# Will this change to a Trainium2 kernel pass its check?

The kernel runs 3 model parts in a row (pe, gru, lumina) on the 8 cores of one Trainium2 chip. It is written with Tile and Bass and kept as a source tree under src/, which a build step joins into one file. The check builds it, runs it in the instruction-level simulator with the race detector on, and compares the outputs with a reference. The source before the change passes.

## The change

~~~diff
--- a/src/common/banks.py
+++ b/src/common/banks.py
@@ -11,12 +11,12 @@
     ("score", (3, 4, 5), "att", "att", ("max_first",)),
     ("out", (6, 7), "att", "att", ()),
     ("own", (1, 2), "att", "att", ("max", "max_first")),
-    ("mod", (0,), "att", "att", ("max",)),
     ("wo", (0, 1, 2, 3), "wo", "wo", ()),
     ("norm_b", (0, 1), "wo", "wo", ("wo",)),
     ("wo_b", (6,), "wo", "wo", ()),
     ("norm", (4, 5), "wo", "wo", ()),
     ("warm_wo", (3,), "wo", "wo", ("wo",)),
+    ("mod", (7,), "wo", "wo", ()),
     ("up", (0, 1, 2, 3, 6, 7, 4, 5), "up", "up", ()),
     ("down", (0, 1, 2, 3), "down", "down", ()),
     ("rows0", (4, 7), "gru_out", "gru_out", ()),
@@ -34,7 +34,6 @@
     ("warm_in", (3,), "l_in", "l_in", ()),
     ("pack", (0, 1, 2), "l_qkv", "l_qkv", ()),
     ("mean", (3, 4), "l_qkv", "l_qkv", ()),
-    ("rows0_last", (5,), "l_qkv", "l_qkv", ()),
     ("l_v", (6, 7), "l_qkv", "l_qkv", ()),
     ("l_score", (0, 1, 2), "l_att", "l_att", ()),
     ("l_max", (3, 4, 5), "l_att", "l_att", ()),
@@ -47,6 +46,8 @@
     ("rows1_early", (2,), "l_wo", "l_wo", ("part",)),
     ("l_norm", (3, 4), "l_wo", "l_wo", ()),
     ("warm_wo2", (5,), "l_wo", "l_wo", ()),
+    ("down_late", (5,), "l_wo", "l_wo", ("warm_wo2",)),
+    ("rows0_late", (6,), "l_wo", "l_wo", ("part",)),
     ("gate", (0, 2), "l_ff", "l_ff", ()),
     ("gated", (1, 6), "l_ff", "l_ff", ()),
     ("part2", (3, 4, 5, 7), "l_down", "l_down", ()),
--- a/src/lumina/layer.py
+++ b/src/lumina/layer.py
@@ -16,6 +16,6 @@
     mixed = attention.run(k, turns, v, early.seed, early.make)
     early.keep()
     output.partials(k, mixed)
-def middle(k, x, idle):
-    return output.finish(k, x, idle)
+def middle(k, x, idle, fill):
+    return output.finish(k, x, idle, fill)
 
--- a/src/lumina/output.py
+++ b/src/lumina/output.py
@@ -24,7 +24,7 @@
         mark = k.pe.mark(product(m, 1))
         spreads.append(reduce.spread(k, m, banks_of(m), mark))
         reduce.send(k, "att", spreads, "nall")
-def finish(k, x_mark, idle):
+def finish(k, x_mark, idle, fill):
     nc, sb = k.nc, k.sb
     idle()
     k.dve.after(k.dve, x_mark)
@@ -41,9 +41,10 @@
         k, x2_mark, sb.l_x2[:, :, :], sb.l_x2b[:, :, :], (k.dve, x2_mark - 1), sb.l_c[:, :, :], sb.l_sq2[:, :, :], sb.l_rstd[:, 1], sb.l_rstd[:, 0], KC, OWN, WIDTH,
         consts.eps(k, EPS), BANKS_NORM, sb.l_h2[:, :, :], sb.l_g2[:, :], mod.vector(k, SHIFT_M, 0, KC), PARTS, gather,
     )
-    for count in (3, 6):
-        next(steps)
-        warm(k, BANK_SPARE, count)
+    next(steps)
+    warm(k, BANK_SPARE, 3)
+    next(steps)
+    fill()
     norm.finish(steps)
     return x2_mark
 
--- a/src/lumina/plan.py
+++ b/src/lumina/plan.py
@@ -6,7 +6,7 @@
 ROWS = (
     ("l_w_qkv", W0, (P, 12, 576), BF, "down", "l_qkv"),
     ("l_w_o", W0 + 13824, (P, 2, 1536), BF, "down", "l_wo"),
-    ("l_w_mod", DN_TAIL_AT + 4096, (P, 12, 1152), BF, "start", "wo"),
+    ("l_w_mod", DN_TAIL_AT, (P, 12, 1152), BF, "start", "wo"),
     ("l_w_gate", W0 + 47616, (P, 12, 512), BF, "gru", "l_ff"),
     ("l_w_up", W0 + 59904, (P, 12, 512), BF, "gru", "l_ff"),
     ("l_w_down", W0 + 72192, (P, 4, 1536), BF, "gru", "l_down"),
@@ -69,7 +69,7 @@
 def trunk_use(rows):
     return [row[0] for row in rows if row[0] not in AFTER_TRUNK]
 HEADS_USE = ("k_mats", "k_minus", "pe_y0", "g_hT", "g_w_o", "g_b_o", "g_yT", "l_qa", "l_ka", "l_va", "l_m2", "l_PT", "l_lnr", "l_rl", "l_mix", "l_w_o", "l_send", "l_recv")
-MIDDLE_USE = ("k_mats", "k_eps", "pe_y0n", "g_yT", "g_y1", "l_mod", "l_g2", "l_recv", "l_x2", "l_xT", "l_x2b", "l_c", "l_sq2", "l_rstd", "l_h2", "l_h2all")
+MIDDLE_USE = ("k_mats", "k_eps", "v_cols", "w_dn_last", "pe_hid", "pe_x2", "pe_y0", "pe_y0n", "g_yT", "g_y1", "l_mod", "l_g2", "l_recv", "l_x2", "l_xT", "l_x2b", "l_c", "l_sq2", "l_rstd", "l_h2", "l_h2all")
 TAIL_USE = (
     "k_mats", "l_mod", "l_recv", "l_x2", "l_h2all", "l_w_gate", "l_w_up", "l_w_down", "l_sg", "l_hid", "l_send", "l_c2", "l_y", "l_yn",
 )
--- a/src/lumina/project.py
+++ b/src/lumina/project.py
@@ -50,7 +50,7 @@
 def angled(k, i, normed):
     sb = k.sb
     return rope.products(k, sb.l_qg[:, i], (k.dve, normed), sb.l_cosT[:, :], sb.l_sinT[:, :], sb.l_t1[:, i], sb.l_t2[:, i], None)
-def run(k, fold, tables, ones, beside):
+def run(k, fold, tables, ones):
     gains = [gain for gain, _ in packs(k)]
     k.dve.after(k.act, tables)
     k.act.after(k.pool, ones)
@@ -65,7 +65,6 @@
     marks[2] = angled(k, 2, head_norm(k, 2, raws[2], squares[2], gains[2]))
     turns[0] = turn(k, 0, marks[0])
     v = values(k, fold, 1)
-    beside()
     for i in (1, 2):
         turns[i] = turn(k, i, marks[i])
     return turns, v
--- a/src/pe/attention.py
+++ b/src/pe/attention.py
@@ -83,8 +83,6 @@
     if h == 1:
         k.pool.after(k.dve, s.divided[job])
         k.x.scatter(f"mix{j}", sb.pe_mixall[:, :, own : own + each], sb.pe_mix[:, :, own : own + each])
-        if j < 2:
-            k.x.arrived(k.pool, f"mix{j}")
 def begin(k, p, n):
     for which in range(2):
         p.turns[1, which].hold(k.pe)
--- a/src/pe/layer.py
+++ b/src/pe/layer.py
@@ -27,7 +27,7 @@
     projected, s = first.run(k, loads)
     for key in ("open", "h"):
         k.x.arrived(k.sp, key)
-    for key, out, in_ in (*lumina_load.mod_weights(k), *load.output_weights(k), *up, *down_last):
+    for key, out, in_ in (*lumina_load.mod_weights(k), *load.output_weights(k), *up):
         k.stream.push(key, out, in_)
     own, sent = [], k.x.so_far()
     def behind_projections():
@@ -38,21 +38,16 @@
             k.stream.push(key, out, in_, marks)
     def after_maxes():
         own.append(output.Own(k, loads.own, s.wide.read[s.wide.count - 1]))
-        def column(j):
-            k.pe.after(*s.narrow.read[s.narrow.count - 1])
-            k.mod = mod.columns(k, k.silu, (j,))
-        calls = [*(lambda j=j: column(j) for j in range(9)), lambda: own.append(mod.keep(k, k.mod))]
-        for i, call in enumerate(own[0].calls()):
-            calls.insert(2 * i, call)
-        return calls
+        return own[0].calls()
     attention.run(k, projected, s, behind_projections, after_maxes)
-    own, read = own
-    k.pe.after(k.dve, read)
+    columns = iter(range(9))
+    def fill(count):
+        k.mod = mod.columns(k, k.silu, [next(columns) for _ in range(count)])
+    h2 = output.run(k, own[0].mark, lambda count: warm(k, banks.of("warm_wo"), count), fill)
+    tables.use(k, tables.GELU)
+    mod.send(k, mod.keep(k, k.mod), h2)
     k.x.arrived(k.sp, "mix2")
-    k.stream.each(down_tail, 4, 1, [(k.pe, k.mod)])
-    h2 = output.run(k, own.mark, lambda count: warm(k, banks.of("warm_wo"), count))
-    tables.use(k, tables.GELU)
-    mod.send(k, read, h2)
+    k.stream.each([*down_tail, *down_last], 4, 1, [(k.pe, k.mod)])
     act, x2_mark = mlp.up(k, h2)
     tables.use(k, tables.GATES)
     for line in (k.act, k.dve):
@@ -63,5 +58,5 @@
     entry = gru_layer.Entry(k, gru_layer.small_loads(k, [(k.pe, k.wo_done)]))
     angles = lumina_layer.Angles(k)
     y = mlp.down(k, act, x2_mark, entry.chunk)
-    return y, lambda: mlp.last_product(k), entry, angles
+    return y, entry, angles
 
--- a/src/pe/mlp.py
+++ b/src/pe/mlp.py
@@ -1,9 +1,10 @@
 from src.common import banks, vectors
 from src.common.names import ACT, ALU, P
 from src.pe.config import HIDDEN, KC, OWN
-from src.pe.plan import DN_HEAD
+from src.pe.plan import DN_COLS, DN_HEAD
 HC = HIDDEN // P
-BANKS, BANKS_DOWN, BANK_LAST = banks.of("up"), banks.of("down"), banks.of("down_last")
+BANKS, BANKS_DOWN = banks.of("up"), banks.of("down")
+NOW = DN_COLS // P
 def up(k, ready):
     nc, sb = k.nc, k.sb
     act = {}
@@ -35,7 +36,7 @@
     nc, sb = k.nc, k.sb
     y = {}
     k.dve.after(k.dve, x2_mark)
-    for m in range(KC - 1):
+    for m in range(NOW):
         ps = sb.bank(BANKS_DOWN[m % 4])[:, 0:OWN]
         k.pe.after(k.act, act[24 + m % 4])
         k.pe.after(k.dve, y.get(m - 4))
@@ -50,12 +51,12 @@
         follow(m, y[m])
     k.down_done = k.pe.n
     return y
-def last_product(k):
-    ps = k.sb.bank(BANK_LAST)[:, 0:OWN]
+def late_chunk(k, y, m, bank):
+    ps, cols = k.sb.bank(bank)[:, 0:OWN], slice((m - NOW) * P, (m - NOW + 1) * P)
     k.stream.wait(k.pe, "w_dn_last")
     for j in range(HC):
-        inst = k.nc.tensor.matmul(ps, lhsT=k.sb.w_dn_last[:, j], rhs=k.sb.pe_hid[:, j], start=(j == 0), stop=(j == HC - 1))
-    return ps, k.pe.mark(inst)
+        inst = k.nc.tensor.matmul(ps, lhsT=k.sb.w_dn_last[:, j, cols], rhs=k.sb.pe_hid[:, j], start=(j == 0), stop=(j == HC - 1))
+    output_chunk(k, y, m, ps, k.pe.mark(inst))
 class RowsOf:
     def __init__(self, k, y, banks):
         self.k, self.y = k, y
@@ -72,12 +73,15 @@
         k.act.after(k.pe, self.turned)
         wide = k.act.mark(k.nc.scalar.copy(sb.pe_y0n[:, 0, cols], self.a[:, cols]))
         return wide, k.act.mark(k.nc.scalar.copy(sb.pe_y0n[0:32, 1, cols], self.b[:, cols]))
-def last_rows(k, y, bank):
-    nc, sb, m = k.nc, k.sb, KC - 1
-    a, b, cols = sb.bank_bf(bank)[:, 0:P], sb.bank_bf(bank)[0:32, P : 2 * P], slice(m * P, (m + 1) * P)
-    k.pe.after(k.dve, y[m])
-    nc.tensor.transpose(a, sb.pe_y0[:, m, 0:P], sb.k_ident[:, :])
-    k.act.after(k.pe, k.pe.mark(nc.tensor.transpose(b, sb.pe_y0[:, m, P:OWN], sb.k_ident[:, :])))
+def late_rows(k, y, bank):
+    nc, sb, n = k.nc, k.sb, (KC - NOW) * P
+    a, b, cols = sb.bank_bf(bank)[:, 0:n], sb.bank_bf(bank)[0:32, n : 2 * n], slice(NOW * P, KC * P)
+    for m in range(NOW, KC):
+        k.pe.after(k.dve, y[m])
+        at = slice((m - NOW) * P, (m - NOW + 1) * P)
+        nc.tensor.transpose(a[:, at], sb.pe_y0[:, m, 0:P], sb.k_ident[:, :])
+        inst = nc.tensor.transpose(b[:, at], sb.pe_y0[:, m, P:OWN], sb.k_ident[:, :])
+    k.act.after(k.pe, k.pe.mark(inst))
     wide = k.act.mark(nc.scalar.copy(sb.pe_y0n[:, 0, cols], a))
     return wide, k.act.mark(nc.scalar.copy(sb.pe_y0n[0:32, 1, cols], b))
 
--- a/src/pe/output.py
+++ b/src/pe/output.py
@@ -14,15 +14,16 @@
         k, nc, sb, half = self.k, self.k.nc, self.k.sb, i // 2
         ps = sb.bank_bf(BANKS_OWN[half])[:, 0 : 4 * OWN].rearrange("p (k t) -> p k t", k=4)
         for c in (2 * i, 2 * i + 1):
-            out = ps[:, c % 4, 0:P].rearrange("p (i b) -> p i b", i=8)
-            nc.tensor.transpose(out, sb.pe_xo[:, 0, c * P : (c + 1) * P], sb.k_ident.rearrange("p (b i) -> p i b", i=8))
+            nc.tensor.transpose(ps[:, c % 4, 0:P], sb.pe_xo[:, 0, c * P : (c + 1) * P], sb.k_ident[:, :])
             inst = nc.tensor.transpose(ps[:, c % 4, P:OWN], sb.pe_xo[:, 1, c * P : (c + 1) * P], sb.k_ident[:, 0:32])
         if i % 2:
             k.dve.after(k.pe, k.pe.mark(inst))
             k.dve.after(k.pool, k.cols)
             rows = slice(4 * half, 4 * half + 4)
-            bias = sb.v_bols[:, rows].unsqueeze(2).broadcast_to([P, 4, OWN])
-            self.mark = k.dve.mark(nc.vector.tensor_tensor(out=sb.pe_x2e[:, rows], in0=ps, in1=bias, op=ALU.add))
+            x, wide = sb.pe_x2e[:, rows], sb.v_bols[:, rows].unsqueeze(2)
+            by_block, bias = x[:, :, A].rearrange("p k (i b) -> p k i b", b=16), wide.unsqueeze(3).broadcast_to([P, 4, 8, 16])
+            nc.vector.tensor_tensor(out=by_block, in0=ps[:, :, A].rearrange("p k (b i) -> p k i b", i=8), in1=bias, op=ALU.add)
+            self.mark = k.dve.mark(nc.vector.tensor_tensor(out=x[:, :, B], in0=ps[:, :, B], in1=wide.broadcast_to([P, 4, OWN - P]), op=ALU.add))
 def first_tokens(k, x_mark):
     nc, sb = k.nc, k.sb
     for j in range(2):
@@ -59,7 +60,7 @@
     mark = k.dve.mark(nc.vector.tensor_add(x, t, x))
     k.act.after(k.dve, mark)
     return mark, (k.act, k.act.mark(nc.scalar.copy(sb.pe_x2b[:, :, B], x)))
-def run(k, x_mark, warm):
+def run(k, x_mark, warm, fill):
     sb, eps = k.sb, consts.eps(k, EPS)
     mark, parts = first_tokens(k, x_mark)
     (last_mark, rounded), ready = last_tokens(k), []
@@ -68,15 +69,18 @@
         eps, BANKS_NORM, sb.pe_h2[:, :, A], lambda i: vectors.col(k, "pe_g_m", i), lambda i: vectors.col(k, "pe_b_m", i),
     )
     next(first)
+    fill(3)
     last = norm.short_norm(
         k, last_mark, sb.pe_x2e[:, :, B], sb.pe_x2b[:, :, B], rounded, sb.pe_cb[:, :, :], sb.pe_sq[:, :, B], sb.pe_rstd[:, 1, B], sb.pe_rstd[:, 0, B], KC, OWN - P,
         WIDTH, eps, BANKS_NORM_B, sb.pe_h2[:, :, B], vectors.col(k, "pe_g_m", 0, KC), vectors.col(k, "pe_b_m", 0, KC), (slice(0, KC),), lambda i, m: ready.append((k.dve, m)),
     )
     next(last)
+    fill(1)
     next(first)
-    warm(3)
+    fill(3)
     next(last)
-    warm(5)
+    fill(2)
+    warm(9)
     marks = norm.finish(first)
     norm.finish(last)
     return [marks[0], marks[1], ready[-1]]
--- a/src/pe/plan.py
+++ b/src/pe/plan.py
@@ -1,15 +1,15 @@
 from src.common.names import BF, F32, P
 W_QKV, W_O, W_UP, W_DN, A0 = 4096, 10240, 26624, 92160, 157696
-DN_HEAD_AT, DN_TAIL_AT = W_DN + 8192, W_DN + 29696
-DN_HEAD, DN_COLS = 12, 7 * P
+DN_HEAD_AT, DN_TAIL_AT = W_DN + 16384, W_DN + 34816
+DN_HEAD, DN_COLS = 12, 6 * P
 ROWS = (
     ("w_qkv", W_QKV, (P, 3, 8, P), BF, "start", "qkv"),
     ("w_o", W_O, (P, 8, 1024), BF, "start", "wo"),
     ("w_up", W_UP, (P, 8, 8, 512), BF, "start", "up"),
-    ("w_dn_last", W_DN, (P, 32, P), BF, "start", "l_in"),
+    ("w_dn_last", W_DN, (P, 32, 2 * P), BF, "up", "l_wo"),
     ("w_dn", DN_HEAD_AT, (P, DN_HEAD, DN_COLS), BF, "att", "down"),
     ("w_dn_tail", DN_TAIL_AT, (P, 32 - DN_HEAD, DN_COLS), BF, "up", "down"),
-    ("pe_xo", DN_TAIL_AT, (P, 2, 1024), BF, "start", "att"),
+    ("pe_xo", W_DN, (P, 2, 1024), BF, "start", "att"),
     ("pe_hn", DN_HEAD_AT, (P, 3, 1024), BF, "start", "qkv"),
     ("pe_x", DN_HEAD_AT + 6144, (P, 2, 1024), BF, "start", "qkv"),
     ("pe_t2", DN_HEAD_AT + 10240, (P, 2, 512), BF, "start", "qkv"),
@@ -39,15 +39,15 @@
     ("pe_rl", A0 + 22720, (P, 512), F32, "att", "att"),
     ("pe_mix", A0 + 24768, (P, 8, 160), BF, "att", "wo"),
     ("pe_x2e", W_QKV, (P, 8, 160), F32, "att", "up"),
-    ("pe_x2", A0, (P, 8, 160), F32, "up", "l_in"),
+    ("pe_x2", A0, (P, 8, 160), F32, "up", "l_wo"),
     ("pe_x2b", A0 + 5120, (P, 8, 160), BF, "wo", "wo"),
     ("pe_c", A0 + 7680, (P, 8, 128), F32, "wo", "wo"),
     ("pe_cb", A0 + 11776, (P, 8, 32), F32, "wo", "wo"),
     ("pe_sq", A0 + 12800, (P, 8, 160), BF, "wo", "wo"),
     ("pe_h2", A0 + 15360, (P, 8, 160), BF, "wo", "up"),
     ("pe_rstd", A0 + 17920, (P, 2, 160), F32, "wo", "wo"),
-    ("pe_hid", A0 + 29184, (P, 32, 160), BF, "up", "l_in"),
-    ("pe_y0", A0 + 19200, (P, 8, 160), BF, "down", "l_att"),
+    ("pe_hid", A0 + 29184, (P, 32, 160), BF, "up", "l_wo"),
+    ("pe_y0", A0 + 19200, (P, 8, 160), BF, "down", "l_wo"),
     ("pe_y0n", A0 + 21760, (P, 2, 1024), BF, "down", "l_wo"),
 )
 
--- a/src/schedule.py
+++ b/src/schedule.py
@@ -15,51 +15,52 @@
         stages(k)
 def stages(k):
     sb = k.sb
-    y0, y0_last, y1 = Rows(k, "y0", 10, 896), Rows(k, "y0_last", 10, 128), Rows(k, "y1", 6, 768)
+    y0, y0_last, y1 = Rows(k, "y0", 10, 768), Rows(k, "y0_last", 10, 256), Rows(k, "y1", 6, 768)
     y2 = [Rows(k, "y2a", 2, 768), Rows(k, "y2b", 2, 768)]
     with passage(k, "trunk", plan.trunk_use(sb.rows), (), (y0, y1)):
-        y, last_product, entry, angles = pe.run(k)
+        y, entry, angles = pe.run(k)
         angles.spread(k)
         ones, folded, y0_rows = enter.blank(k), fold.Fold(k), mlp.RowsOf(k, y, banks.of("rows0"))
-        g, late = gru.run(k, entry, lambda: lumina.prefetch_late(k), folded, angles.make)
+        g, late = gru.run(k, entry, lambda: None, folded, angles.make)
         x, free = enter.norm_and_send(k, g, late, lambda: y0_rows.turn(range(3)))
         folded.scale()
         folded.weights()
         last = rows_of(k, sb.l_xT[:, 0:6], (k.dve, x), banks.of("rows1_late"), sb.g_y1[:, 1], k.act)
-        y0_rows.turn(range(3, 7))
-        wide, narrow = y0_rows.copy(slice(0, 896))
+        y0_rows.turn(range(3, 6))
+        wide, narrow = y0_rows.copy(slice(0, 768))
         for line, mark in free:
             k.pe.after(line, mark)
         project.seed(k, folded, (0,))
         k.pe.after(k.act, last)
-        mlp.output_chunk(k, y, 7, *last_product())
+        mlp.late_chunk(k, y, 7, banks.of("down_last"))
         k.pe.after(k.act, narrow)
         project.seed(k, folded, (1,))
         enter.blank_rows(k)
         k.x.arrived(k.pool, "nall")
-        wide_rows, narrow_rows = (0, sb.pe_y0n[:, 0, 0:896], (k.act, wide)), (8, sb.pe_y0n[0:32, 1, 0:896], (k.act, narrow))
+        wide_rows, narrow_rows = (0, sb.pe_y0n[:, 0, 0:768], (k.act, wide)), (8, sb.pe_y0n[0:32, 1, 0:768], (k.act, narrow))
         k.x.to_first([y0.pieces(k, wide_rows, narrow_rows), y1.pieces(k, (4, sb.g_y1[0:32, 1], (k.act, last)))])
-        marks = []
-        turns, v = project.run(k, folded, angles.mark, ones, lambda: marks.extend(mlp.last_rows(k, y, banks.of("rows0_last"))))
+        k.x.arrived(k.sp, "nall")
+        lumina.prefetch_late(k)
+        turns, v = project.run(k, folded, angles.mark, ones)
     early = gru.Early(k, g)
     with passage(k, "heads", plan.HEADS_USE):
         lumina.weigh_heads(k, turns, v, early)
-    def send_early():
-        mark = early.rows()
+    marks = []
+    def early_rows():
+        marks.append(early.rows())
         warm(k, banks.of("warm_wo2"), 2)
-        k.x.arrived(k.pool, "att1")
-        wide_rows, narrow_rows = (0, sb.pe_y0n[:, 0, 896:1024], (k.act, marks[0])), (8, sb.pe_y0n[0:32, 1, 896:1024], (k.act, marks[1]))
-        k.x.to_first([y1.pieces(k, (0, sb.g_y1[0:64, 0], mark)), y0_last.pieces(k, wide_rows, narrow_rows)])
     with passage(k, "middle", plan.MIDDLE_USE, (y0, y0_last, y1)):
-        x2 = lumina.middle(k, x, send_early)
+        x2 = lumina.middle(k, x, early_rows, lambda: mlp.late_chunk(k, y, 6, banks.of("down_late")))
+        wide, narrow = mlp.late_rows(k, y, banks.of("rows0_late"))
+        wide_rows, narrow_rows = (0, sb.pe_y0n[:, 0, 768:1024], (k.act, wide)), (8, sb.pe_y0n[0:32, 1, 768:1024], (k.act, narrow))
+        k.x.to_first([y1.pieces(k, (0, sb.g_y1[0:64, 0], marks[0])), y0_last.pieces(k, wide_rows, narrow_rows)])
         for out in (y0, y0_last, y1):
             out.arrived(k, k.sp)
         k.x.arrived(k.sp, "h2b")
-        warm(k, banks.of("warm_wo2"), 6)
         tables.use(k, tables.SILU)
     k.core = k.nc.partition_id()
-    y0.store(k, k.outs[0], slice(0, 896))
-    y0_last.store(k, k.outs[0], slice(896, 1024))
+    y0.store(k, k.outs[0], slice(0, 768))
+    y0_last.store(k, k.outs[0], slice(768, 1024))
     y1.store(k, k.outs[1])
     with passage(k, "tail", plan.TAIL_USE, y2[:1], y2[1:]):
         mlp_of_lumina.run(k, x2, lambda part, rows, ready: k.x.to_first([y2[part].pieces(k, (0, rows, ready))]))
~~~

## Review

The change moves pe_xo, l_w_mod and the mod bank, splits the down projection at six chunks, and drops three arrived waits. In which order does src/pe/layer.py push weight loads and wait for exchanges?

~~~text
$ cat -n src/pe/layer.py | sed -n '1,66p'
1	from src.common import banks, consts, tables, vectors
2	from src.common.lines import Batch
3	from src.common.warm import warm
4	from src.gru import layer as gru_layer
5	from src.lumina import layer as lumina_layer
6	from src.lumina import load as lumina_load
7	from src.lumina import mod
8	from src.pe import attention, first, load, mlp, output
9	class Loads:
10	    def __init__(self, k):
11	        tc = k.tc
12	        self.early, self.late, self.consts, self.minus, self.qkv = (Batch(tc, n) for n in ("early", "late", "consts", "minus", "qkv"))
13	        self.angles, self.cond, self.own = (Batch(tc, n) for n in ("angles", "cond", "own"))
14	        self.x = [Batch(tc, f"x{t}") for t in range(3)]
15	def start(k):
16	    loads = Loads(k)
17	    k.x.open(k.pool, k.sb.x_open)
18	    consts.load(k, loads.consts)
19	    vectors.load_early(k, loads.early)
20	    tables.use(k, tables.GATES)
21	    load.x_and_weights(k, loads)
22	    return loads
23	def run(k):
24	    nc, sb = k.nc, k.sb
25	    loads = start(k)
26	    up, (down, down_tail, down_last) = load.up_weights(k), load.down_weights(k)
27	    projected, s = first.run(k, loads)
28	    for key in ("open", "h"):
29	        k.x.arrived(k.sp, key)
30	    for key, out, in_ in (*lumina_load.mod_weights(k), *load.output_weights(k), *up, *down_last):
31	        k.stream.push(key, out, in_)
32	    own, sent = [], k.x.so_far()
33	    def behind_projections():
34	        k.x.departed(k.pool, sent)
35	        k.sp.after(k.pool, k.pool.mark(nc.gpsimd.nop()))
36	        marks = [*projected.read.values(), *((k.pe, turn.turned) for turn in projected.turns.values())]
37	        for key, out, in_ in down:
38	            k.stream.push(key, out, in_, marks)
39	    def after_maxes():
40	        own.append(output.Own(k, loads.own, s.wide.read[s.wide.count - 1]))
41	        def column(j):
42	            k.pe.after(*s.narrow.read[s.narrow.count - 1])
43	            k.mod = mod.columns(k, k.silu, (j,))
44	        calls = [*(lambda j=j: column(j) for j in range(9)), lambda: own.append(mod.keep(k, k.mod))]
45	        for i, call in enumerate(own[0].calls()):
46	            calls.insert(2 * i, call)
47	        return calls
48	    attention.run(k, projected, s, behind_projections, after_maxes)
49	    own, read = own
50	    k.pe.after(k.dve, read)
51	    k.x.arrived(k.sp, "mix2")
52	    k.stream.each(down_tail, 4, 1, [(k.pe, k.mod)])
53	    h2 = output.run(k, own.mark, lambda count: warm(k, banks.of("warm_wo"), count))
54	    tables.use(k, tables.GELU)
55	    mod.send(k, read, h2)
56	    act, x2_mark = mlp.up(k, h2)
57	    tables.use(k, tables.GATES)
58	    for line in (k.act, k.dve):
59	        k.x.departed(line, k.x.so_far())
60	    gru_layer.prefetch(k, lumina_load.projection_weights(k))
61	    lumina_layer.prefetch_early(k)
62	    k.gains = mod.gains(k)
63	    entry = gru_layer.Entry(k, gru_layer.small_loads(k, [(k.pe, k.wo_done)]))
64	    angles = lumina_layer.Angles(k)
65	    y = mlp.down(k, act, x2_mark, entry.chunk)
66	    return y, lambda: mlp.last_product(k), entry, angles
~~~

Lines 30-31 push mod_weights, output_weights, up and down_last on k.stream before attention; line 52 streams down_tail after mix2 is awaited on sp at line 51. How does src/common/stream.py order each push, on which queue, with which semaphores, and what does each(…) wait for?

~~~text
$ cat -n src/common/stream.py | sed -n '1,34p'
1	LANES = 6
2	class Stream:
3	    def __init__(self, tc, sp):
4	        self.sp = sp
5	        self.sems = [tc.alloc_semaphore(f"stream_{i}") for i in range(LANES)]
6	        self.count = 0
7	        self.at = {}
8	    def push(self, key, out, in_, free=(), most=LANES):
9	        i, lane = self.count, self.count % LANES
10	        if i >= most:
11	            self.arrived(self.sp, i - most)
12	        for line, mark in free:
13	            self.sp.after(line, mark)
14	        self.sp.e.dma_start(out=out, in_=in_).then_inc(self.sems[lane], 16)
15	        self.at[key] = i
16	        self.count += 1
17	    def pieces(self, key, parts, free=(), most=LANES):
18	        for i, (out, in_) in enumerate(parts):
19	            self.push((key, i), out, in_, free, most)
20	        self.at[key] = self.count - 1, len(parts)
21	    def each(self, loads, most, chunks, free=()):
22	        for key, out, in_ in loads:
23	            parts = [(out[:, i : i + chunks], in_[:, i : i + chunks]) for i in range(0, out.shape[1], chunks)]
24	            self.pieces(key, parts, free, most)
25	    def wait(self, line, key):
26	        last, count = self.at[key] if isinstance(self.at[key], tuple) else (self.at[key], 1)
27	        for i in range(max(last - count + 1, last - LANES + 1), last + 1):
28	            self.arrived(line, i)
29	    def arrived(self, line, i):
30	        lane, value = i % LANES, 16 * (i // LANES + 1)
31	        name = f"stream_{lane}"
32	        if line.seen.get(name, 0) < value:
33	            line.e.wait_ge(self.sems[lane], value)
34	            line.seen[name] = value
~~~

src/common/stream.py lines 8-12 make push i wait on sp for push i minus most. Which banks and sections stand in src/common/banks.py beside mod, and what is checked there?

~~~text
$ cat -n src/common/banks.py | sed -n '1,67p'
1	from src.common.stages import STAGES
2	ROWS = (
3	    ("tile", (0, 1, 4, 5), "start", "qkv", ()),
4	    ("q", (2,), "start", "qkv", ()),
5	    ("k", (3,), "start", "qkv", ()),
6	    ("pair", (4, 5), "start", "qkv", ("tile",)),
7	    ("v", (6,), "start", "qkv", ()),
8	    ("spare", (7,), "start", "qkv", ()),
9	    ("max", (0, 1, 2), "att", "att", ()),
10	    ("max_first", (1, 2, 3, 4), "att", "att", ("max",)),
11	    ("score", (3, 4, 5), "att", "att", ("max_first",)),
12	    ("out", (6, 7), "att", "att", ()),
13	    ("own", (1, 2), "att", "att", ("max", "max_first")),
14	    ("mod", (0,), "att", "att", ("max",)),
15	    ("wo", (0, 1, 2, 3), "wo", "wo", ()),
16	    ("norm_b", (0, 1), "wo", "wo", ("wo",)),
17	    ("wo_b", (6,), "wo", "wo", ()),
18	    ("norm", (4, 5), "wo", "wo", ()),
19	    ("warm_wo", (3,), "wo", "wo", ("wo",)),
20	    ("up", (0, 1, 2, 3, 6, 7, 4, 5), "up", "up", ()),
21	    ("down", (0, 1, 2, 3), "down", "down", ()),
22	    ("rows0", (4, 7), "gru_out", "gru_out", ()),
23	    ("gate_rx", (0, 1), "gru", "gru", ()),
24	    ("gate_z", (2, 3), "gru", "gru", ()),
25	    ("gate_h", (4,), "gru", "gru", ()),
26	    ("state", (5, 6), "down", "gru", ()),
27	    ("warm_gru", (7,), "gru", "gru", ()),
28	    ("shift", (7, 3), "gru", "gru", ("gate_z", "warm_gru")),
29	    ("angles", (1,), "gru", "gru", ("gate_rx",)),
30	    ("late", (1, 3), "gru", "gru_out", ("gate_rx", "gate_z", "shift", "angles")),
31	    ("norm_x", (0, 2), "gru_out", "l_in", ()),
32	    ("rows1_late", (5,), "gru_out", "l_in", ()),
33	    ("down_last", (5,), "l_in", "l_in", ("rows1_late",)),
34	    ("warm_in", (3,), "l_in", "l_in", ()),
35	    ("pack", (0, 1, 2), "l_qkv", "l_qkv", ()),
36	    ("mean", (3, 4), "l_qkv", "l_qkv", ()),
37	    ("rows0_last", (5,), "l_qkv", "l_qkv", ()),
38	    ("l_v", (6, 7), "l_qkv", "l_qkv", ()),
39	    ("l_score", (0, 1, 2), "l_att", "l_att", ()),
40	    ("l_max", (3, 4, 5), "l_att", "l_att", ()),
41	    ("l_out", (3, 4, 5), "l_att", "l_att", ("l_max",)),
42	    ("l_row", (6, 7), "l_att", "l_att", ()),
43	    ("warm_att", (7,), "l_att", "l_att", ("l_row",)),
44	    ("early", (7,), "l_att", "l_att", ("l_row", "warm_att")),
45	    ("part", (0, 1, 2, 6), "l_wo", "l_wo", ()),
46	    ("sum", (7, 0), "l_wo", "l_wo", ("part",)),
47	    ("rows1_early", (2,), "l_wo", "l_wo", ("part",)),
48	    ("l_norm", (3, 4), "l_wo", "l_wo", ()),
49	    ("warm_wo2", (5,), "l_wo", "l_wo", ()),
50	    ("gate", (0, 2), "l_ff", "l_ff", ()),
51	    ("gated", (1, 6), "l_ff", "l_ff", ()),
52	    ("part2", (3, 4, 5, 7), "l_down", "l_down", ()),
53	    ("sum2", (0, 6), "l_down", "l_down", ()),
54	    ("rows2", (1, 2), "l_down", "l_down", ()),
55	)
56	def checked(rows):
57	    stage, table = STAGES.index, {}
58	    for i, (name, banks, first, last, _) in enumerate(rows):
59	        for other, others, a, b, _ in rows[:i]:
60	            meet = stage(first) <= stage(b) and stage(a) <= stage(last) and set(banks) & set(others)
61	            assert not meet or other in rows[i][4], (other, name)
62	        table[name] = banks
63	    return table
64	TABLE = checked(ROWS)
65	def of(name):
66	    banks = TABLE[name]
67	    return banks[0] if len(banks) == 1 else banks
~~~

Open hazards: bank 7 of mod against out (att) and up; mix0 and mix1 waits dropped on pool; w_dn_last over pe_xo. Tables have clash checks. How do the engine lines in src/common/lines.py count and wait?

~~~text
$ cat -n src/common/lines.py | sed -n '1,36p'
1	from src.common.cores import arms
2	class Line:
3	    def __init__(self, tc, engine, name):
4	        self.e, self.name = engine, name
5	        self.sem = tc.alloc_semaphore(f"line_{name}")
6	        self.n = 0
7	        self.seen = {}
8	    def mark(self, inst):
9	        inst.then_inc(self.sem, 1)
10	        self.n += 1
11	        return self.n
12	    def chain(self, inst):
13	        value = self.mark(inst)
14	        self.after(self, value)
15	        return value
16	    def after(self, line, value):
17	        if value and self.seen.get(line.name, 0) < value:
18	            self.e.wait_ge(line.sem, value)
19	            self.seen[line.name] = value
20	class Batch:
21	    def __init__(self, tc, name):
22	        self.name, self.sem, self.n = name, tc.alloc_semaphore(f"batch_{name}"), 0
23	    def load(self, engine, out, in_):
24	        engine.dma_start(out=out, in_=in_).then_inc(self.sem, 16)
25	        self.n += 16
26	        return self
27	    def done(self, line):
28	        if line.seen.get(self.name, 0) < self.n:
29	            line.e.wait_ge(self.sem, self.n)
30	            line.seen[self.name] = self.n
31	def load_own(engine, loads):
32	    for _, rank in arms(engine):
33	        for batch, out, by_rank in loads:
34	            engine.dma_start(out=out, in_=by_rank[rank]).then_inc(batch.sem, 16)
35	    for batch, _, _ in loads:
36	        batch.n += 16
~~~

In src/pe/output.py, which PE and DVE steps surround the places where the change inserts fill(3), fill(1), fill(3) and fill(2), and who waits for mix0, mix1 and mix2?

~~~text
$ cat -n src/pe/output.py | sed -n '1,80p'
1	from src.common import banks, consts, norm, vectors
2	from src.common.names import ALU, P
3	from src.pe.config import EPS, KC, OWN, WIDTH
4	BANKS, BANK_B, BANKS_OWN, BANKS_NORM, BANKS_NORM_B = (banks.of(name) for name in ("wo", "wo_b", "own", "norm", "norm_b"))
5	A, B = slice(0, P), slice(P, OWN)
6	class Own:
7	    def __init__(self, k, batch, free):
8	        self.k = k
9	        batch.done(k.pe)
10	        k.pe.after(*free)
11	    def calls(self):
12	        return [lambda i=i: self.quarter(i) for i in range(4)]
13	    def quarter(self, i):
14	        k, nc, sb, half = self.k, self.k.nc, self.k.sb, i // 2
15	        ps = sb.bank_bf(BANKS_OWN[half])[:, 0 : 4 * OWN].rearrange("p (k t) -> p k t", k=4)
16	        for c in (2 * i, 2 * i + 1):
17	            out = ps[:, c % 4, 0:P].rearrange("p (i b) -> p i b", i=8)
18	            nc.tensor.transpose(out, sb.pe_xo[:, 0, c * P : (c + 1) * P], sb.k_ident.rearrange("p (b i) -> p i b", i=8))
19	            inst = nc.tensor.transpose(ps[:, c % 4, P:OWN], sb.pe_xo[:, 1, c * P : (c + 1) * P], sb.k_ident[:, 0:32])
20	        if i % 2:
21	            k.dve.after(k.pe, k.pe.mark(inst))
22	            k.dve.after(k.pool, k.cols)
23	            rows = slice(4 * half, 4 * half + 4)
24	            bias = sb.v_bols[:, rows].unsqueeze(2).broadcast_to([P, 4, OWN])
25	            self.mark = k.dve.mark(nc.vector.tensor_tensor(out=sb.pe_x2e[:, rows], in0=ps, in1=bias, op=ALU.add))
26	def first_tokens(k, x_mark):
27	    nc, sb = k.nc, k.sb
28	    for j in range(2):
29	        k.x.arrived(k.pe, f"mix{j}")
30	    for i in range(2):
31	        k.stream.wait(k.pe, f"w_o{i}")
32	    k.pe.after(k.dve, x_mark)
33	    k.dve.after(k.dve, x_mark)
34	    read, parts = {}, []
35	    for m in range(KC):
36	        ps = sb.bank(BANKS[m % 4])[:, 0:P]
37	        k.pe.after(k.dve, read.get(m - 4))
38	        for r in range(KC):
39	            inst = nc.tensor.matmul(ps, lhsT=sb.w_o[:, r, m * P : (m + 1) * P], rhs=sb.pe_mixall[:, r, A], start=(r == 0), stop=(r == KC - 1))
40	        k.dve.after(k.pe, k.pe.mark(inst))
41	        x = sb.pe_x2e[:, m, A]
42	        read[m] = k.dve.mark(nc.vector.scalar_tensor_tensor(out=x, in0=ps, scalar=vectors.col(k, "pe_ls_a", m), in1=x, op0=ALU.mult, op1=ALU.add))
43	        k.act.after(k.dve, read[m])
44	        parts.append((sb.pe_x2b[:, m, A], k.act, k.act.mark(nc.scalar.copy(sb.pe_x2b[:, m, A], x))))
45	    return read[KC - 1], parts
46	def last_tokens(k):
47	    nc, sb = k.nc, k.sb
48	    k.x.arrived(k.pe, "mix2")
49	    n = OWN - P
50	    ps = sb.bank(BANK_B)[:, 0 : KC * n].rearrange("p (m t) -> p m t", t=n)
51	    for m in range(KC):
52	        for r in range(KC):
53	            w = sb.w_o[:, r, m * P : (m + 1) * P]
54	            inst = nc.tensor.matmul(ps[:, m], lhsT=w, rhs=sb.pe_mixall[:, r, B], start=m + r == 0, stop=r == KC - 1, skip_group_check=True)
55	    k.wo_done = k.pe.mark(inst)
56	    k.dve.after(k.pe, k.wo_done)
57	    x, t, scale = sb.pe_x2e[:, :, B], sb.pe_cb[:, :, :], vectors.col(k, "pe_ls_a", 0, KC).unsqueeze(2).broadcast_to([P, KC, n])
58	    k.dve.chain(nc.vector.tensor_mul(t, ps, scale))
59	    mark = k.dve.mark(nc.vector.tensor_add(x, t, x))
60	    k.act.after(k.dve, mark)
61	    return mark, (k.act, k.act.mark(nc.scalar.copy(sb.pe_x2b[:, :, B], x)))
62	def run(k, x_mark, warm):
63	    sb, eps = k.sb, consts.eps(k, EPS)
64	    mark, parts = first_tokens(k, x_mark)
65	    (last_mark, rounded), ready = last_tokens(k), []
66	    first = norm.feature_norm(
67	        k, sb.pe_x2e[:, :, A], mark, parts, sb.pe_c[:, :, :], sb.pe_sq[:, :, A], sb.pe_rstd[:, 1, A], sb.pe_rstd[:, 0, A], KC, P, WIDTH,
68	        eps, BANKS_NORM, sb.pe_h2[:, :, A], lambda i: vectors.col(k, "pe_g_m", i), lambda i: vectors.col(k, "pe_b_m", i),
69	    )
70	    next(first)
71	    last = norm.short_norm(
72	        k, last_mark, sb.pe_x2e[:, :, B], sb.pe_x2b[:, :, B], rounded, sb.pe_cb[:, :, :], sb.pe_sq[:, :, B], sb.pe_rstd[:, 1, B], sb.pe_rstd[:, 0, B], KC, OWN - P,
73	        WIDTH, eps, BANKS_NORM_B, sb.pe_h2[:, :, B], vectors.col(k, "pe_g_m", 0, KC), vectors.col(k, "pe_b_m", 0, KC), (slice(0, KC),), lambda i, m: ready.append((k.dve, m)),
74	    )
75	    next(last)
76	    next(first)
77	    warm(3)
78	    next(last)
79	    warm(5)
80	    marks = norm.finish(first)
~~~

In src/lumina/mod.py, what do columns, keep and send wait for, which bank do they use, and which engine reads it?

~~~text
$ cat -n src/lumina/mod.py | sed -n '1,42p'
1	from src.common import banks, vectors
2	from src.common.names import ACT, P
3	from src.lumina.config import GAIN_A, GAIN_M, KC, SHIFT_A
4	BANK = banks.of("mod")
5	def vector(k, which, c=0, count=1):
6	    at = KC * which + c
7	    return k.sb.l_mod[:, :, :].rearrange("p r j -> p (r j)")[:, at : at + count]
8	def condition(k, batch, bank):
9	    nc, sb = k.nc, k.sb
10	    ps = sb.bank_bf(bank)[:, 0:KC]
11	    batch.done(k.pe)
12	    k.act.after(k.pe, k.pe.mark(nc.tensor.transpose(ps, sb.v_cond[:, :], sb.k_ident[0:KC, 0:KC])))
13	    nc.scalar.copy(sb.l_c1[:, :], ps)
14	    k.pool.after(k.act, k.act.mark(nc.scalar.activation(out=sb.l_th[:, :], in_=ps, func=ACT.Tanh, scale=0.5)))
15	    k.pool.chain(nc.gpsimd.tensor_mul(sb.l_c0[:, :], sb.l_th[:, :], sb.l_c1[:, :]))
16	    k.pool.chain(nc.gpsimd.tensor_add(sb.l_c0[:, :], sb.l_c0[:, :], sb.l_c1[:, :]))
17	    return k.pool.chain(nc.gpsimd.tensor_scalar_mul(sb.l_silu[:, :], sb.l_c0[:, :], 0.5))
18	def chunk(k, j, silu):
19	    nc, sb = k.nc, k.sb
20	    k.pe.after(k.pool, silu)
21	    for i in range(3):
22	        k.stream.wait(k.pe, f"l_mod{i}")
23	    for c in range(KC):
24	        inst = nc.tensor.matmul(sb.bank(BANK)[:, j : j + 1], lhsT=sb.l_w_mod[:, c, j * P : (j + 1) * P], rhs=sb.l_silu[:, c : c + 1], start=(c == 0), stop=(c == KC - 1))
25	    return inst
26	def columns(k, silu, blocks):
27	    for j in blocks:
28	        inst = chunk(k, j, silu)
29	    return k.pe.mark(inst)
30	def keep(k, mark):
31	    k.dve.after(k.pe, mark)
32	    return k.dve.mark(k.nc.vector.tensor_add(k.sb.l_modown[:, :], k.sb.bank(BANK)[:, 0:9], vectors.col(k, "lumina_b_mod", 0, 9)))
33	def send(k, read, past):
34	    for line, m in (*past, (k.dve, read)):
35	        k.pool.after(line, m)
36	    k.x.gather("mod", k.sb.l_mod[:, :, :], k.sb.l_modown[:, :])
37	def gains(k):
38	    nc, sb = k.nc, k.sb
39	    k.x.arrived(k.dve, "mod")
40	    nc.vector.tensor_copy(sb.l_sh[:, :], vector(k, SHIFT_A, 0, KC))
41	    nc.vector.tensor_scalar_add(sb.l_g1[:, :], vector(k, GAIN_A, 0, KC), 1.0)
42	    return k.dve.mark(nc.vector.tensor_scalar_add(sb.l_g2[:, :], vector(k, GAIN_M, 0, KC), 1.0))
~~~

In src/pe/attention.py, which marks read banks 6 and 7 of out?

~~~text
$ cat -n src/pe/attention.py | sed -n '1,80p'
1	from src.common import banks, softmax
2	from src.common.names import AXIS, P
3	from src.pe.config import CHUNKS, ORDER, SCALE, TILES
4	PIECES = ((0, 512), (512, 768))
5	BANKS_NARROW, BANKS_WIDE, BANKS_FIRST = banks.of("max")[:1], banks.of("max")[1:2], banks.of("max_first")[::2]
6	BANKS_SCORE, BANKS_OUT, BANKS_EARLY = banks.of("score"), banks.of("out"), banks.of("tile")[:2]
7	JOBS = [(j, h) for j in range(len(CHUNKS)) for h in range(2)]
8	WAIT, SPARE = 0, 15
9	EARLY = 1
10	LATER = (1, 3)
11	class State:
12	    def __init__(self, k, p):
13	        self.p = p
14	        self.narrow, self.wide, self.wide_first = (softmax.Pass(slots) for slots in (BANKS_NARROW, BANKS_WIDE, BANKS_FIRST))
15	        self.score_ring, self.early_ring = softmax.Pass(BANKS_SCORE), softmax.Pass(BANKS_EARLY)
16	        self.rows, self.scored, self.weighed, self.inverse, self.divided = {}, {}, {}, {}, {}
17	        self.first, self.maxes, row = [], [], None
18	        for i, job in enumerate(JOBS):
19	            first, second, finish = max_units(k, self, job, i < EARLY)
20	            self.first += first if i < EARLY else []
21	            units = second if i < EARLY else [unit for pair in zip(first, second) for unit in pair]
22	            at = 0 if i == 1 else 2
23	            self.maxes += [*units[:at], *([row] if row else []), *units[at:]]
24	            row = finish
25	        self.maxes += [lambda: None, row]
26	    def early(self, k, count):
27	        for _ in range(count):
28	            self.first.pop(0)()
29	def max_units(k, s, job, early):
30	    sb, nc = k.sb, k.nc
31	    j, h = job
32	    _, _, t0, n, _, _ = CHUNKS[j]
33	    tiles = n // P
34	    m, marks = sb.pe_m1[:, h, 0:tiles], []
35	    def unit(t, i):
36	        k0, width = PIECES[i]
37	        if (t, i) == (0, 0):
38	            s.p.turns[ORDER.index(j), 0].hold(k.pe)
39	        ring = ((s.early_ring if early else s.narrow), (s.wide if s.score_ring.count else s.wide_first))[i]
40	        softmax.max_unit(k, ring, sb.pe_qa[:, h, t0 + t * P : t0 + (t + 1) * P], sb.pe_ka[:, h], k0, width, sb.pe_m2[:, h, t, i : i + 1])
41	        if (t, i) == (tiles - 1, 1):
42	            k.dve.after(*ring.read[ring.count - 1])
43	            marks.append(k.dve.mark(nc.vector.reduce_max(out=m, in_=sb.pe_m2[:, h, 0:tiles], axis=AXIS.X)))
44	    def finish():
45	        s.rows[job] = k.act, softmax.max_rows(k, m, marks[0], tiles, s.narrow, sb.pe_qa[64:65, h, t0 : t0 + n], k.act)
46	    return [lambda t=t: unit(t, 0) for t in range(tiles)], [lambda t=t: unit(t, 1) for t in range(tiles)], finish
47	def units_of(job):
48	    tiles = 512 // CHUNKS[job[0]][3]
49	    return [(job, t, tiles) for t in range(0, TILES, tiles)]
50	def score(k, s, job, t, tiles):
51	    sb, (j, h) = k.sb, job
52	    _, _, t0, n, _, _ = CHUNKS[j]
53	    probs = (sb.pe_PT0, sb.pe_PT1)[h]
54	    if t == 0:
55	        k.pe.after(*s.rows[job])
56	    free = (k.pe, s.weighed.get((j - 1, h, t + tiles - 1)))
57	    keys = [sb.pe_ka[:, h, u * P : (u + 1) * P] for u in range(t, t + tiles)]
58	    s.scored[job, t] = softmax.score_unit(k, s.score_ring, sb.pe_qa[:, h, t0 : t0 + n], keys, n, SCALE, probs[:, t : t + tiles, 0:n], free)
59	def value(k, s, job, t, tiles):
60	    sb, (j, h) = k.sb, job
61	    n = CHUNKS[j][3]
62	    probs = (sb.pe_PT0, sb.pe_PT1)[h]
63	    if t == 0:
64	        k.pe.after(k.dve, s.divided.get((j - 1, h)))
65	    for u in range(t, t + tiles):
66	        s.weighed[j, h, u] = softmax.value_unit(k, sb.bank(BANKS_OUT[h])[:, 0:n], sb.pe_va[:, u, h * P : h * P + P], probs[:, u, 0:n], s.scored[job, t], u == 0, u == TILES - 1)
67	def invert(k, s, job):
68	    sb, (j, h) = k.sb, job
69	    n = CHUNKS[j][3]
70	    mine, sums = softmax.halves(h == 1)
71	    k.act.after(k.pe, s.weighed[j, h, TILES - 1])
72	    k.act.after(k.dve, s.divided.get((j - 1, h)))
73	    k.act.chain(softmax.log(k, sb.pe_ln[mine, 0:n], sb.bank(BANKS_OUT[h])[sums, 0:n]))
74	    s.inverse[job] = k.act.mark(softmax.inverse(k, sb.pe_rl[mine, 0:n], sb.pe_ln[mine, 0:n]))
75	def divide(k, s, job):
76	    sb, (j, h) = k.sb, job
77	    _, _, _, n, each, own = CHUNKS[j]
78	    mine = softmax.halves(h == 1)[0]
79	    src = sb.bank(BANKS_OUT[h])[mine, 0:n].rearrange("p (c w) -> p c w", w=each)
80	    rec = sb.pe_rl[mine, 0:n].rearrange("p (c w) -> p c w", w=each)
~~~

How does the rest of that file order jobs, scatter and the last reads of the out banks?

~~~text
$ cat -n src/pe/attention.py | sed -n '80,132p'
80	    rec = sb.pe_rl[mine, 0:n].rearrange("p (c w) -> p c w", w=each)
81	    k.dve.after(k.act, s.inverse[job])
82	    s.divided[job] = k.dve.mark(k.nc.vector.tensor_mul(sb.pe_mix[mine, :, own : own + each], src, rec))
83	    if h == 1:
84	        k.pool.after(k.dve, s.divided[job])
85	        k.x.scatter(f"mix{j}", sb.pe_mixall[:, :, own : own + each], sb.pe_mix[:, :, own : own + each])
86	        if j < 2:
87	            k.x.arrived(k.pool, f"mix{j}")
88	def begin(k, p, n):
89	    for which in range(2):
90	        p.turns[1, which].hold(k.pe)
91	    k.pe.after(k.pool, p.blank)
92	    for pair in n.copied.values():
93	        k.pe.after(*pair)
94	    return State(k, p)
95	def run(k, p, s, behind_projections, after_maxes):
96	    for n in (0, 2):
97	        p.turns[n, 1].hold(k.pe)
98	    for n, which in ((1, 0), (2, 1)):
99	        k.pe.after(*p.raw[n, which])
100	    k.pe.after(*s.early_ring.read[s.early_ring.count - 1])
101	    maxes = s.maxes
102	    units = [unit for job in JOBS for unit in units_of(job)]
103	    later, last = {}, []
104	    for call in p.beside:
105	        maxes.pop(0)()
106	        call()
107	    k.pe.after(*s.wide_first.read[s.wide_first.count - 1])
108	    beside = len(maxes)
109	    for i in range(len(units) + 2 + LATER[-1]):
110	        if i < len(units):
111	            score(k, s, *units[i])
112	        if i < len(p.late):
113	            p.late[i]()
114	        if i == len(p.late):
115	            p.vectors()
116	            behind_projections()
117	        while maxes and len(maxes) > beside - (i + 1 - WAIT) * beside / (len(units) - SPARE - WAIT):
118	            maxes.pop(0)()
119	            if not maxes:
120	                last = after_maxes()
121	        if last:
122	            last.pop(0)()
123	        if 2 <= i < len(units) + 2:
124	            job, t, tiles = units[i - 2]
125	            k.pe.after(*p.values[(1, 1, 1, 1, 2, 2, 2, 2, 0, 0)[t]])
126	            value(k, s, job, t, tiles)
127	            if t + tiles == TILES:
128	                later[i + LATER[0]] = lambda job=job: invert(k, s, job)
129	                later[i + LATER[1]] = lambda job=job: divide(k, s, job)
130	        if i in later:
131	            later[i]()
132	    return s
~~~

In src/pe/mlp.py, what does up wait for before writing bank 7?

~~~text
$ cat -n src/pe/mlp.py | sed -n '1,80p'
1	from src.common import banks, vectors
2	from src.common.names import ACT, ALU, P
3	from src.pe.config import HIDDEN, KC, OWN
4	from src.pe.plan import DN_HEAD
5	HC = HIDDEN // P
6	BANKS, BANKS_DOWN, BANK_LAST = banks.of("up"), banks.of("down"), banks.of("down_last")
7	def up(k, ready):
8	    nc, sb = k.nc, k.sb
9	    act = {}
10	    for line, mark in ready:
11	        k.pe.after(line, mark)
12	    for j in range(HC):
13	        ps = sb.bank(BANKS[j % 8])[:, 0:OWN]
14	        if j % 4 == 0:
15	            k.stream.wait(k.pe, f"w_up{j // 4}")
16	        k.pe.after(k.act, act.get(j - 8))
17	        for c in range(KC):
18	            inst = nc.tensor.matmul(ps, lhsT=sb.w_up[:, j // 4, c, (j % 4) * P : (j % 4 + 1) * P], rhs=sb.pe_h2[:, c], start=(c == 0), stop=(c == KC - 1))
19	        k.act.after(k.pe, k.pe.mark(inst))
20	        act[j] = k.act.mark(nc.scalar.activation(out=sb.pe_hid[:, j], in_=ps, func=ACT.Gelu_apprx_tanh, bias=vectors.col(k, "pe_b_up", j), scale=1.0))
21	        if j % 4 == 3:
22	            k.up_done[j // 4] = k.pe.n
23	    bias = sb.v_bdls[:, :].unsqueeze(2).broadcast_to([P, KC, OWN])
24	    k.dve.after(*ready[-1])
25	    k.x2_moved = k.dve.mark(nc.vector.tensor_tensor(out=sb.pe_x2[:, :, :], in0=sb.pe_x2e[:, :, :], in1=bias, op=ALU.add))
26	    return act, k.x2_moved
27	def output_chunk(k, y, m, ps, mark):
28	    k.dve.after(k.pe, mark)
29	    y[m] = k.dve.mark(
30	        k.nc.vector.scalar_tensor_tensor(
31	            out=k.sb.pe_y0[:, m], in0=ps, scalar=vectors.col(k, "pe_ls_m", m), in1=k.sb.pe_x2[:, m], op0=ALU.mult, op1=ALU.add
32	        )
33	    )
34	def down(k, act, x2_mark, follow):
35	    nc, sb = k.nc, k.sb
36	    y = {}
37	    k.dve.after(k.dve, x2_mark)
38	    for m in range(KC - 1):
39	        ps = sb.bank(BANKS_DOWN[m % 4])[:, 0:OWN]
40	        k.pe.after(k.act, act[24 + m % 4])
41	        k.pe.after(k.dve, y.get(m - 4))
42	        for j in range(HC):
43	            if m == 0:
44	                k.pe.after(k.act, act[j])
45	                if j % 4 == 0:
46	                    k.stream.wait(k.pe, f"w_dn{j // 4}")
47	            w = sb.w_dn[:, j] if j < DN_HEAD else sb.w_dn_tail[:, j - DN_HEAD]
48	            inst = nc.tensor.matmul(ps, lhsT=w[:, m * P : (m + 1) * P], rhs=sb.pe_hid[:, j], start=(j == 0), stop=(j == HC - 1))
49	        output_chunk(k, y, m, ps, k.pe.mark(inst))
50	        follow(m, y[m])
51	    k.down_done = k.pe.n
52	    return y
53	def last_product(k):
54	    ps = k.sb.bank(BANK_LAST)[:, 0:OWN]
55	    k.stream.wait(k.pe, "w_dn_last")
56	    for j in range(HC):
57	        inst = k.nc.tensor.matmul(ps, lhsT=k.sb.w_dn_last[:, j], rhs=k.sb.pe_hid[:, j], start=(j == 0), stop=(j == HC - 1))
58	    return ps, k.pe.mark(inst)
59	class RowsOf:
60	    def __init__(self, k, y, banks):
61	        self.k, self.y = k, y
62	        self.a, self.b = k.sb.bank_bf(banks[0]), k.sb.bank_bf(banks[1])[0:32]
63	    def turn(self, chunks):
64	        k, sb = self.k, self.k.sb
65	        for m in chunks:
66	            k.pe.after(k.dve, self.y[m])
67	            k.nc.tensor.transpose(self.a[:, m * P : (m + 1) * P], sb.pe_y0[:, m, 0:P], sb.k_ident[:, :])
68	            inst = k.nc.tensor.transpose(self.b[:, m * P : (m + 1) * P], sb.pe_y0[:, m, P:OWN], sb.k_ident[:, :])
69	        self.turned = k.pe.mark(inst)
70	    def copy(self, cols):
71	        k, sb = self.k, self.k.sb
72	        k.act.after(k.pe, self.turned)
73	        wide = k.act.mark(k.nc.scalar.copy(sb.pe_y0n[:, 0, cols], self.a[:, cols]))
74	        return wide, k.act.mark(k.nc.scalar.copy(sb.pe_y0n[0:32, 1, cols], self.b[:, cols]))
75	def last_rows(k, y, bank):
76	    nc, sb, m = k.nc, k.sb, KC - 1
77	    a, b, cols = sb.bank_bf(bank)[:, 0:P], sb.bank_bf(bank)[0:32, P : 2 * P], slice(m * P, (m + 1) * P)
78	    k.pe.after(k.dve, y[m])
79	    nc.tensor.transpose(a, sb.pe_y0[:, m, 0:P], sb.k_ident[:, :])
80	    k.act.after(k.pe, k.pe.mark(nc.tensor.transpose(b, sb.pe_y0[:, m, P:OWN], sb.k_ident[:, :])))
~~~

src/pe/mlp.py lines 10-17 make PE wait for the h2 marks, w_up0 and w_up1 before bank 7 at j=5, and the change drops k.pe.after(k.dve, read); attention lines 82-85 and output line 37 order bank 7 after divide. In src/common/norm.py, can any h2 mark come after keep, and what follows each yield?

~~~text
$ cat -n src/common/norm.py | sed -n '1,73p'
1	from src.common.names import ACT, ALU, P
2	def affine(k, line, out, x, scale, shift):
3	    if line is k.act:
4	        return line.mark(k.nc.scalar.activation(out=out, in_=x, func=ACT.Identity, scale=scale, bias=shift))
5	    return line.mark(k.nc.vector.tensor_scalar(out=out, in0=x, scalar1=scale, scalar2=shift, op0=ALU.mult, op1=ALU.add))
6	def sums(k, parts, bank, n):
7	    ps = k.sb.bank(bank)[:, 0:n]
8	    for i, (part, line, mark) in enumerate(parts):
9	        k.pe.after(line, mark)
10	        inst = k.nc.tensor.matmul(ps, lhsT=k.sb.k_ones[:, :], rhs=part, start=(i == 0), stop=(i == len(parts) - 1))
11	    return k.pe.mark(inst)
12	def root(k, bank, n, mark, width, eps, ln, rstd):
13	    nc = k.nc
14	    k.act.after(k.pe, mark)
15	    m = k.act.mark(nc.scalar.activation(out=ln, in_=k.sb.bank(bank)[:, 0:n], func=ACT.Ln, scale=1.0 / width, bias=eps))
16	    k.act.after(k.act, m)
17	    m = k.act.mark(nc.scalar.activation(out=rstd, in_=ln, func=ACT.Exp, scale=-0.5))
18	    return m
19	def finish(steps):
20	    while True:
21	        try:
22	            next(steps)
23	        except StopIteration as end:
24	            return end.value
25	def feature_norm(k, x, x_mark, parts, c, sq, ln, rstd, chunks, n, width, eps, banks, out, gain, bias):
26	    nc, sb = k.nc, k.sb
27	    total = sums(k, parts, banks[0], n)
28	    mean = sb.bank(banks[0])[:, 0:n].unsqueeze(1).broadcast_to([P, chunks, n])
29	    k.dve.after(k.pe, total)
30	    k.dve.after(k.dve, x_mark)
31	    half, squares, centred = chunks // 2, [], {}
32	    for a, b in ((0, half), (half, chunks)):
33	        centred[a] = k.dve.mark(
34	            nc.vector.scalar_tensor_tensor(out=c[:, a:b], in0=mean[:, a:b], scalar=-1.0 / width, in1=x[:, a:b], op0=ALU.mult, op1=ALU.add)
35	        )
36	        k.act.after(k.dve, centred[a])
37	        m = k.act.mark(nc.scalar.activation(out=sq[:, a:b], in_=c[:, a:b], func=ACT.Square))
38	        squares += [(sq[:, i], k.act, m) for i in range(a, b)]
39	    yield
40	    total = sums(k, squares, banks[1], n)
41	    m = root(k, banks[1], n, total, width, eps, ln, rstd)
42	    yield
43	    k.dve.after(k.act, m)
44	    k.dve.after(k.dve, centred[half])
45	    scaled = [k.dve.mark(nc.vector.tensor_mul(c[:, a:b], c[:, a:b], rstd.unsqueeze(1).broadcast_to([P, half, n]))) for a, b in ((0, half), (half, chunks))]
46	    marks = []
47	    for line, rows in ((k.act, range(half + 1)), (k.dve, range(half + 1, chunks))):
48	        for i in rows:
49	            line.after(k.dve, scaled[i // half])
50	            last = affine(k, line, out[:, i], c[:, i], gain(i), bias(i))
51	        marks.append((line, last))
52	    return marks
53	def short_norm(k, x_mark, x, xb, ready, c, sq, ln, rstd, chunks, n, width, eps, banks, out, gain, bias, parts, follow):
54	    nc, sb = k.nc, k.sb
55	    wide = lambda column: column.unsqueeze(2).broadcast_to([P, column.shape[1], n])
56	    row = lambda ap, count=chunks: ap.unsqueeze(1).broadcast_to([P, count, n])
57	    total = sums(k, [(xb[:, i], *ready) for i in range(chunks)], banks[0], n)
58	    k.dve.after(k.pe, total)
59	    k.dve.after(k.dve, x_mark)
60	    centred = k.dve.chain(nc.vector.scalar_tensor_tensor(out=c, in0=row(sb.bank(banks[0])[:, 0:n]), scalar=-1.0 / width, in1=x, op0=ALU.mult, op1=ALU.add))
61	    k.act.after(k.dve, centred)
62	    squared = k.act.mark(nc.scalar.activation(out=sq, in_=c, func=ACT.Square))
63	    yield
64	    total = sums(k, [(sq[:, i], k.act, squared) for i in range(chunks)], banks[1], n)
65	    m = root(k, banks[1], n, total, width, eps, ln, rstd)
66	    k.dve.after(k.act, squared)
67	    gained = k.dve.mark(nc.vector.tensor_mul(c, c, wide(gain)))
68	    yield
69	    k.dve.after(k.dve, gained)
70	    k.dve.after(k.act, m)
71	    for i, part in enumerate(parts):
72	        k.dve.chain(nc.vector.tensor_mul(c[:, part], c[:, part], row(rstd, part.stop - part.start)))
73	        follow(i, k.dve.mark(nc.vector.tensor_add(out[:, part], c[:, part], wide(bias[:, part]))))
~~~

src/common/norm.py showed no h2 mark made after keep. Where in src/ does PE wait for a DVE mark, so that some wait between keep and bank 7 of up could be found?

~~~text
$ grep -rnE 'k\.pe\.after\(|pe\.e\.|tc\.custom|def passage|fence|barrier' src
src/pe/first.py:49:            self.k.pe.after(*pair)
src/pe/first.py:81:        k.pe.after(k.dve, self.vector)
src/pe/first.py:161:        k.pe.after(*p.values[2])
src/pe/norm.py:31:    k.pe.after(k.dve, s.rows[t])
src/pe/output.py:10:        k.pe.after(*free)
src/pe/output.py:32:    k.pe.after(k.dve, x_mark)
src/pe/output.py:37:        k.pe.after(k.dve, read.get(m - 4))
src/pe/layer.py:42:            k.pe.after(*s.narrow.read[s.narrow.count - 1])
src/pe/layer.py:50:    k.pe.after(k.dve, read)
src/pe/mlp.py:11:        k.pe.after(line, mark)
src/pe/mlp.py:16:        k.pe.after(k.act, act.get(j - 8))
src/pe/mlp.py:40:        k.pe.after(k.act, act[24 + m % 4])
src/pe/mlp.py:41:        k.pe.after(k.dve, y.get(m - 4))
src/pe/mlp.py:44:                k.pe.after(k.act, act[j])
src/pe/mlp.py:66:            k.pe.after(k.dve, self.y[m])
src/pe/mlp.py:78:    k.pe.after(k.dve, y[m])
src/pe/project.py:13:    k.pe.after(k.dve, early)
src/pe/project.py:44:            k.pe.after(*(free() if free else s.raw[n - 1, which]))
src/pe/project.py:80:    k.pe.after(*free)
src/pe/project.py:81:    k.pe.after(*s.raw[n, V])
src/pe/attention.py:55:        k.pe.after(*s.rows[job])
src/pe/attention.py:64:        k.pe.after(k.dve, s.divided.get((j - 1, h)))
src/pe/attention.py:91:    k.pe.after(k.pool, p.blank)
src/pe/attention.py:93:        k.pe.after(*pair)
src/pe/attention.py:99:        k.pe.after(*p.raw[n, which])
src/pe/attention.py:100:    k.pe.after(*s.early_ring.read[s.early_ring.count - 1])
src/pe/attention.py:107:    k.pe.after(*s.wide_first.read[s.wide_first.count - 1])
src/pe/attention.py:125:            k.pe.after(*p.values[(1, 1, 1, 1, 2, 2, 2, 2, 0, 0)[t]])
src/gru/output.py:23:            k.pe.after(line, marks[last])
src/gru/output.py:39:    k.pe.after(*mark)
src/gru/layer.py:26:        k.pe.after(k.act, fold.rows)
src/gru/state.py:35:    k.pe.after(k.dve, zh)
src/gru/state.py:37:    k.pe.after(k.dve, new)
src/gru/steps.py:28:        k.pe.after(k.act if c < 4 else k.dve, (g.heads if c < 4 else g.tails)[s])
src/gru/steps.py:69:    k.pe.after(k.dve, y_last)
src/schedule.py:32:            k.pe.after(line, mark)
src/schedule.py:34:        k.pe.after(k.act, last)
src/schedule.py:36:        k.pe.after(k.act, narrow)
src/common/norm.py:9:        k.pe.after(line, mark)
src/common/sections.py:3:def passage(k, name, uses, rows=(), sends=()):
(62 lines in all)
~~~

No other PE wait was listed between them. In src/common/sections.py, does passage order engines between sections, and which accesses does it declare?

~~~text
$ cat -n src/common/sections.py | sed -n '1,13p'
1	from contextlib import contextmanager
2	@contextmanager
3	def passage(k, name, uses, rows=(), sends=()):
4	    lines = (k.pe, k.act, k.dve, k.pool) if uses else ()
5	    done = {(r.got, 1): [r.buf[:, :, :]] for r in rows}
6	    if uses:
7	        fin = k.tc.alloc_semaphore(f"fin_{name}")
8	        done[fin, len(lines)] = [*k.sb.whole(uses), *(r.buf[:, :, :] for r in sends)]
9	    with k.tc.tile_critical(name=name, done=done):
10	        yield
11	        for line in lines:
12	            line.after(line, line.n)
13	            line.e.nop().then_inc(fin, 1)
~~~

Passage lines 11-13 make each engine in lines (pe, act, dve, pool, if uses is given) wait for its own marks and then increment fin. Open: readers of the mix waits on pool. Does the check report the unordered bank 7?

## Verdict

1. The change moves mod from bank 0 (att) to bank 7 (wo), calls keep after output.run and drops k.pe.after(k.dve, read) (src/pe/layer.py 50).
2. Bank 7 against out: divide reads it on DVE (src/pe/attention.py 79-82). PE waits for later DVE marks (src/pe/output.py 37) before the first fill. Closed.
3. Bank 7 against up: keep reads columns 0:9 on DVE (src/lumina/mod.py 31-32). In up, j=5 writes BANKS[5]=7 (src/common/banks.py 20). PE has waited for the h2 marks, all made before keep (src/common/norm.py 47-51, 73), and for w_up0 and w_up1; act.get(-3) is empty (src/pe/mlp.py 10-16, src/common/lines.py 17). mod.send makes only pool wait. The passage fence comes at the section's end (src/common/sections.py 11-13). Nothing orders read and write. Fires.
4. Bytes: w_dn_last ends at W_DN+16384, where w_dn begins; w_dn ends at W_DN+34816. DMA over pe_xo and l_w_mod waits for k.mod (src/common/stream.py 12-14). Closed.
5. Open, lighter: the dropped pool waits for mix0 and mix1 (PE still waits, src/pe/output.py 29).
6. Step 3 weighs most: data race.

Forecast: data race.

## The check

~~~text
tile_stack_pe_gru_lumina.py: 48 modules, 2319 lines
E   concourse.bass_interp.WorkerRaceCondition: Worker process crashed during simulation: 1 (exit code 1), 2 (exit code 1), 3 (exit code 1), 4 (exit code 1), 5 (exit code 1), 6 (exit code 1), 7 (exit code 1), 8 (exit code 1)
E   Worker 1 raised bass_rust.PsumBankConflict: PSUM bank conflict (core 0): PE WRITE(psum_banks) and the earlier DVE READ(psum_banks) both use PSUM bank 7, partitions 0-31, and nothing orders them: the earlier instruction is DVE instruction #116 and engine PE is only synchronized with DVE instructions through #115. Two engines may not access one 2048-byte PSUM bank within the same 32-partition quadrant at the same time, reads included and whether or not their bytes overlap (here partitions 0-127 on DVE and 0-127 on PE): the bank is one single-ported RAM per partition and the hardware does not arbitrate. On trn2 the NEFF runs to completion and NRT reports TRAINIUM_NC_ERROR_TYPE_PSUM_COLLISION (NRT_EXEC_COMPLETED_WITH_ERR, code 1004), a colliding read can return corrupted data and a colliding Activation or DVE write is mostly dropped; measured for every pairing of a PE write, an Activation read or write and a DVE read or write in one block, clean across quadrants and across banks. Order the two with a semaphore wait, or put them on different banks. (neuron-cc's scheduler fences such p
E   Prior Instruction I-2077 : DVE TensorTensor wait:S[line_pe]>=204 out=[dt.float32@timed_kernel/l_modown_183_set:[[9, 128], [1, 9]]] in=[dt.float32@psum_banks_set+3584:[[4096, 128], [1, 9]], dt.float32@timed_kernel/v_cols_102_set+80:[[128, 128], [1, 9]]] op=AluOpType.add  update:S[line_dve]++1 layer=timed_kernel
E   Current Instruction I-2244 :  PE Matmult out=[dt.float32@psum_banks_set+3584:[[4096, 128], [1, 160]]] in=[dt.bfloat16@timed_kernel/pe_h2_152_set:[[1280, 128], [1, 160]], dt.bfloat16@timed_kernel/w_up_113_set+4224:[[32768, 128], [1, 128]]] start_tensor_calc=True stop_tensor_calc=False tile_size=(128, 128) tile_position=(0, 0)  layer=timed_kernel
E   Prior READ AP: PhysicalAccessPattern(ap=[[4096, 128], [1, 9]], offset=3584, dtype=dt.float32, dynamic_ap_info=None, memref='psum_banks', memsetref='psum_banks_set', shape_register=None, bass_ap=None)
E   Current WRITE AP: PhysicalAccessPattern(ap=[[4096, 128], [1, 160]], offset=3584, dtype=dt.float32, dynamic_ap_info=None, memref='psum_banks', memsetref='psum_banks_set', shape_register=None, bass_ap=None)
E   Prior Instruction Traceback:
E     File "test_sim_stack_pe_gru_lumina.py", line 1161, in test_tile_stack_pe_gru_lumina
E       _rtest()
E     File "test_sim_stack_pe_gru_lumina.py", line 867, in test_tile_stack_pe_gru_lumina
E       _ret = tile_stack_pe_gru_lumina_kernel(tc, ins, outs)
E     File "src/main.py:35, in tile_stack_pe_gru_lumina_kernel
E       schedule__run(k)
E     File "src/schedule.py:15, in schedule__run
E       schedule__stages(k)
E     File "src/schedule.py:21, in schedule__stages
E       y, entry, angles = pe_layer__run(k)
E     File "src/pe/layer.py:48, in pe_layer__run
E       lumina_mod__send(k, lumina_mod__keep(k, k.mod), h2)
E     File "src/lumina/mod.py:32, in lumina_mod__keep
E       return k.dve.mark(k.nc.vector.tensor_add(k.sb.l_modown[:, :], k.sb.bank(lumina_mod__BANK)[:, 0:9], common_vectors__col(k, "lumina_b_mod", 0, 9)))
E   Current Instruction Traceback:
E     File "test_sim_stack_pe_gru_lumina.py", line 1161, in test_tile_stack_pe_gru_lumina
E       _rtest()
E     File "test_sim_stack_pe_gru_lumina.py", line 867, in test_tile_stack_pe_gru_lumina
E       _ret = tile_stack_pe_gru_lumina_kernel(tc, ins, outs)
E     File "src/main.py:35, in tile_stack_pe_gru_lumina_kernel
E       schedule__run(k)
E     File "src/schedule.py:15, in schedule__run
E       schedule__stages(k)
E     File "src/schedule.py:21, in schedule__stages
E       y, entry, angles = pe_layer__run(k)
E     File "src/pe/layer.py:51, in pe_layer__run
E       act, x2_mark = pe_mlp__up(k, h2)
E     File "src/pe/mlp.py:19, in pe_mlp__up
E       inst = nc.tensor.matmul(ps, lhsT=sb.w_up[:, j // 4, c, (j % 4) * common_names__P : (j % 4 + 1) * common_names__P], rhs=sb.pe_h2[:, c], start=(c == 0), stop=(c == pe_config__KC - 1))
E   (The other workers' errors are in this exception's `raised`, and on stderr.)
1 failed
~~~

## Finding the cause

The check reported the PSUM conflict: PE in up wrote bank 7 while only DVE #115 was ordered, and keep was #116 (src/pe/layer.py 48 and 51). What do lines 38 to 56 of src/pe/layer.py now read?

~~~text
$ cat -n src/pe/layer.py | sed -n '36,62p'
36	        marks = [*projected.read.values(), *((k.pe, turn.turned) for turn in projected.turns.values())]
37	        for key, out, in_ in down:
38	            k.stream.push(key, out, in_, marks)
39	    def after_maxes():
40	        own.append(output.Own(k, loads.own, s.wide.read[s.wide.count - 1]))
41	        return own[0].calls()
42	    attention.run(k, projected, s, behind_projections, after_maxes)
43	    columns = iter(range(9))
44	    def fill(count):
45	        k.mod = mod.columns(k, k.silu, [next(columns) for _ in range(count)])
46	    h2 = output.run(k, own[0].mark, lambda count: warm(k, banks.of("warm_wo"), count), fill)
47	    tables.use(k, tables.GELU)
48	    mod.send(k, mod.keep(k, k.mod), h2)
49	    k.x.arrived(k.sp, "mix2")
50	    k.stream.each([*down_tail, *down_last], 4, 1, [(k.pe, k.mod)])
51	    act, x2_mark = mlp.up(k, h2)
52	    tables.use(k, tables.GATES)
53	    for line in (k.act, k.dve):
54	        k.x.departed(line, k.x.so_far())
55	    gru_layer.prefetch(k, lumina_load.projection_weights(k))
56	    lumina_layer.prefetch_early(k)
57	    k.gains = mod.gains(k)
58	    entry = gru_layer.Entry(k, gru_layer.small_loads(k, [(k.pe, k.wo_done)]))
59	    angles = lumina_layer.Angles(k)
60	    y = mlp.down(k, act, x2_mark, entry.chunk)
61	    return y, entry, angles
~~~

Does check.log name any conflict other than bank 7, on any worker?

~~~text
$ grep -rnE 'conflict \(|nothing orders|SemaphoreRace|uninitialized|deadlock' check.log
479:E   Worker 1 raised bass_rust.PsumBankConflict: PSUM bank conflict (core 0): PE WRITE(psum_banks) and the earlier DVE READ(psum_banks) both use PSUM bank 7, partitions 0-31, and nothing orders them: the earlier instruction is DVE instruction #116 and engine PE is only synchronized with DVE instructions through #115
~~~

The one line matched in check.log names the bank 7 pair, for worker 1 (core 0); no other conflict was matched. The patch keeps the mark of keep and lets PE wait for it before up. Does the kernel then pass?

The message names a PE write to PSUM bank 7 (matmul in src/pe/mlp.py, up, with j=5, since BANKS[5] is 7) and an earlier DVE read of it, instruction #116, the tensor_add of keep in src/lumina/mod.py line 32. PE was synchronized with DVE through #115, the h2 marks that up waits for. The change moved mod from bank 0 in att to bank 7 in wo, put keep at src/pe/layer.py line 48, behind output.run, and removed k.pe.after(k.dve, read), which had ordered PE behind the read. mod.send makes pool wait for that mark, but no wait reaches PE before up.

~~~diff
--- a/src/pe/layer.py
+++ b/src/pe/layer.py
@@ -45,7 +45,9 @@
         k.mod = mod.columns(k, k.silu, [next(columns) for _ in range(count)])
     h2 = output.run(k, own[0].mark, lambda count: warm(k, banks.of("warm_wo"), count), fill)
     tables.use(k, tables.GELU)
-    mod.send(k, mod.keep(k, k.mod), h2)
+    read = mod.keep(k, k.mod)
+    mod.send(k, read, h2)
+    k.pe.after(k.dve, read)
     k.x.arrived(k.sp, "mix2")
     k.stream.each([*down_tail, *down_last], 4, 1, [(k.pe, k.mod)])
     act, x2_mark = mlp.up(k, h2)
~~~

PE now waits for the DVE mark of keep before the first matmul of up, so the bank 7 conflict should be gone. The wait cannot form a cycle, because keep waits for PE marks issued earlier. The kernel likely passes; the dropped mix waits on pool remain the lesser doubt.

~~~text
tile_stack_pe_gru_lumina.py: 48 modules, 2321 lines
Relative error of output 0 in the simulator: 2.944e-03
Relative error of output 1 in the simulator: 4.073e-03
Relative error of output 2 in the simulator: 4.555e-03
1 passed
~~~

## Why

The change moved mod from PSUM bank 0 to bank 7, placed keep after output.run, and removed k.pe.after(k.dve, read) from src/pe/layer.py. The DVE tensor_add of keep (src/lumina/mod.py) then read bank 7 as DVE instruction #116, while PE, synchronized only through #115, wrote that bank in up (src/pe/mlp.py, j=5). The check failed with PsumBankConflict on this pair. The patched run kept bank 7 and the late keep, made PE wait for the mark of keep before up, and passed; no run removed the wait with mod still in bank 0.

In the source before and in the version that passed, PE waited for the mark of keep before its next products in the mod bank; in the failing version PE was synchronized one DVE instruction short of it.

Read before the verdict: src/pe/layer.py:1-66, src/common/stream.py:1-34, src/common/banks.py:1-67, src/common/lines.py:1-36, src/pe/output.py:1-80, src/lumina/mod.py:1-42, src/pe/attention.py:1-80, src/pe/attention.py:80-132, src/pe/mlp.py:1-80, src/common/norm.py:1-73, src/common/sections.py:1-13.
